# Will this change to a Trainium2 kernel pass its check?

The kernel runs 3 model parts in a row (fnetl, yuan, dsdec) on the 8 cores of one Trainium2 chip. It is written with Tile and Bass and kept as a source tree under src/, which a build step joins into one file. The check builds it, runs it in the instruction-level simulator with the race detector on, and compares the outputs with a reference. The source before the change passes.

## The change

~~~diff
--- a/src/schedule.py
+++ b/src/schedule.py
@@ -79,7 +79,9 @@
     nc = tc.nc
     def project():
         ex.wait(2)
-        oproj.run(tc, a, "b")
+        banks["x2"] = oproj.products(nc, a, "b")
+    def residual():
+        oproj.residual(nc, a, "b", banks["x2"])
         ex.send(3, a["y_xallb"][:], a["y_xb"][:], GATHER, "R p m t -> S p R m t")
         ex.send(4, a["y_stallb"][:], a["y_stb"][:], GATHER, "R p t -> S (R p) t")
     def stats():
@@ -88,7 +90,7 @@
         banks["rms"] = pool.tile([128, 256], F32, name="y_rmsb")
         nc.scalar.copy(banks["rms"][:], ymlp.rms(tc, a, pool, "b")[:])
     banks = {}
-    mlp = [project, stats] + [lambda i=i: ymlp.scale(tc, a, "b", banks["rms"], ymlp.SLOTS[4 * i : 4 * i + 4]) for i in range(4)]
+    mlp = [project, residual, stats] + [lambda i=i: ymlp.scale(tc, a, "b", banks["rms"], ymlp.SLOTS[4 * i : 4 * i + 4]) for i in range(4)]
     for j in range(6):
         mlp += [lambda j=j: ymlp.gate_b(tc, a, banks, j), lambda j=j: ymlp.up_b(tc, a, pool, banks, j)]
     return Filler(mlp + [lambda r=r, m=m: ymlp.down_b(tc, a, pipe, [r, r + 1], m) for m in range(2) for r in range(0, 8, 2)])
@@ -118,7 +120,7 @@
     keep_warm(nc, a, 8)
     s.advance("y_attn")
     ex.wait(0)
-    oproj.run(tc, a, "a")
+    oproj.residual(nc, a, "a", oproj.products(nc, a, "a"))
     ex.send(1, a["y_xalla"][:], a["y_xa"][:], GATHER, "R p m t -> S p R m t")
     ex.send(5, a["y_stalla"][:], a["y_sta"][:], GATHER, "R p t -> S (R p) t")
     attention.rest()
@@ -136,14 +138,15 @@
     ex.send(6, a["parts_in"][:], a["y_pa"][:], GATHER, "R p k t -> S p R k t")
     mlp.take(1)
     cached.take(4)
+    keep_warm(nc, a, 4)
     s.advance("y_down")
     ex.wait(6)
     s.gate("x3", a["parts_in"][:], "y_down")
 def dsdec(tc, a, s, ex, pool, cached, mlp):
     nc = tc.nc
-    query.enter(tc, a, pool, lambda: cached.take(4))
+    query.enter(tc, a, pool, lambda: (mlp.take(1), cached.take(3)))
     s.advance("d_in")
-    query.run(tc, a, lambda: cached.take(2))
+    query.run(tc, a, lambda: cached.take(3))
     ex.send(7, a["d_qrecv"][:], a["d_qsend"][:], TO_EACH, "R p S x -> S p R x")
     cached.rest()
     mlp.take(3)
@@ -192,19 +195,20 @@
     yplan.loads(s, ins)
     s.mark("x1")
     fplan.late_loads(s, ins)
-    yplan.attention_weights(s, ins)
+    yplan.attention_weights(s, ins, "q")
     s.mark("parts")
+    yplan.attention_weights(s, ins, "kv")
     yplan.output_weights(s, ins)
+    s.mark("y0")
     yplan.gate_weights(s, ins)
-    s.mark("y0")
     yplan.up_weights(s, ins)
-    dplan.latent_weights(s, ins)
     s.mark("x2")
     yplan.down_weights(s, ins)
+    dplan.latent_weights(s, ins)
     dplan.query_weights(s, ins)
     dplan.latents(s, ins, 0)
+    s.mark("x3")
     dplan.latents(s, ins, 1)
-    s.mark("x3")
     dplan.latents(s, ins, 2)
     dplan.ropes(s, ins)
     dplan.output(s, ins)
--- a/src/yuan/oproj.py
+++ b/src/yuan/oproj.py
@@ -1,12 +1,13 @@
 from src.common.base import ACT, ALU, P
 from src.common.pe import chain
 from src.yuan.config import GROUPS, HEADS
-def run(tc, a, g):
-    nc = tc.nc
-    lo, n = GROUPS[g]
-    bank = a.bank((P, 2, n))
+def products(nc, a, g):
+    bank = a.bank((P, 2, GROUPS[g][1]))
     for m in range(2):
         chain(nc, bank[:, m, :], ((a.at("y_wo", 2 * r + h)[:, m::2], a[f"y_mall{g}"][:, r, h, :]) for r in range(8) for h in range(HEADS)))
+    return bank
+def residual(nc, a, g, bank):
+    lo, n = GROUPS[g]
     nc.vector.tensor_tensor(a[f"y_x{g}"][:], bank[:], a["y_res"][:, :, lo : lo + n], ALU.add)
     nc.scalar.activation(a[f"y_sq{g}"][:], a[f"y_x{g}"][:], ACT.Square)
     total = a.bank((1, n))
--- a/src/yuan/plan.py
+++ b/src/yuan/plan.py
@@ -62,8 +62,8 @@
     for name, key in (("y_cos", "yuan_cos"), ("y_sin", "yuan_sin")):
         s.add(f"{name}_rows", ins[key][:256, :].rearrange("(t p) e -> p t e", p=P))
         s.add(f"{name}_rest", ins[key][256:, :])
-def attention_weights(s, ins):
-    for w in "qkv":
+def attention_weights(s, ins, which):
+    for w in which:
         src = ins[f"yuan_w_{w}"].rearrange("(h p k) n -> p h k n", h=2, p=P)
         for h in range(2):
             s.add(f"y_w{w}.{h}", src[:, h])
~~~

## Review

The diff alters src/schedule.py in several hunks: the order of the filler pieces, the take counts, the marks and the order of the weight loads. This read is to find out how advance, gate, mark, banks and Filler are used around those hunks in the unchanged file.

~~~text
$ cat -n src/schedule.py | sed -n '60,139p'
60	        consts.turn_blocks(tc, a)
61	        dtables.build(tc, a)
62	        tables.ropes(tc, a)
63	        for k in range(8):
64	            qkv.fold(tc, a, "y_wq", k)
65	        ffinish.run(tc, a, pool, gated_waits(s, ex, CHUNKS, "parts", fmlp.received(a, CHUNKS - 1), "f_down"))
66	        enter.scaled(tc, a, pool)
67	        ex.send(2 * CHUNKS, a["y_hall"][:], a["y_hsend"][:], GATHER, "R p k t -> S p R k t")
68	        enter.residual(tc, a)
69	        ex.send(2 * CHUNKS + 1, a["y_resin"][:].rearrange("p r m t -> p r (m t)"), a["y_rsend"][:].rearrange("p s d m t -> p (s d) (m t)"), TO_EACH, "R p S x -> S p R x")
70	        for w in "kv":
71	            for k in range(8):
72	                qkv.fold(tc, a, f"y_w{w}", k)
73	        for i in (0, 1):
74	            ex.wait(2 * CHUNKS + i)
75	        to_first(tc, ex, 2 * CHUNKS + 2, y0[:, :], lambda r: y0[80 * r : 80 * r + 80, :], a["f_y"][:])
76	    keep_warm(nc, a, 14)
77	    s.gate("y0", a["y_hall"][:], "f_out")
78	def mlp_pieces(tc, a, ex, pool, pipe):
79	    nc = tc.nc
80	    def project():
81	        ex.wait(2)
82	        oproj.run(tc, a, "b")
83	        ex.send(3, a["y_xallb"][:], a["y_xb"][:], GATHER, "R p m t -> S p R m t")
84	        ex.send(4, a["y_stallb"][:], a["y_stb"][:], GATHER, "R p t -> S (R p) t")
85	    def stats():
86	        ex.wait(3)
87	        ex.wait(4)
88	        banks["rms"] = pool.tile([128, 256], F32, name="y_rmsb")
89	        nc.scalar.copy(banks["rms"][:], ymlp.rms(tc, a, pool, "b")[:])
90	    banks = {}
91	    mlp = [project, stats] + [lambda i=i: ymlp.scale(tc, a, "b", banks["rms"], ymlp.SLOTS[4 * i : 4 * i + 4]) for i in range(4)]
92	    for j in range(6):
93	        mlp += [lambda j=j: ymlp.gate_b(tc, a, banks, j), lambda j=j: ymlp.up_b(tc, a, pool, banks, j)]
94	    return Filler(mlp + [lambda r=r, m=m: ymlp.down_b(tc, a, pipe, [r, r + 1], m) for m in range(2) for r in range(0, 8, 2)])
95	def bulk_send(a, ex, m):
96	    ex.send(m, a[f"y_recvb{m}"][:], a[f"y_partb{m}"][:], TO_EACH, "R p S t -> S p R t")
97	def bulk_rows(tc, a, ex, y1, outs):
98	    nc = tc.nc
99	    bulk_send(a, ex, 1)
100	    yfinish.tail(tc, a, outs[1])
101	    banks = yfinish.own(nc, a)
102	    for m in range(2):
103	        ex.wait(m)
104	        yfinish.add(nc, a, banks, m)
105	    yfinish.rows(nc, a, banks)
106	    to_first(tc, ex, 2, y1, lambda r: y1[r], a["y_rows"][:])
107	    with tc.If(nc.sync.partition_id() == 0):
108	        yfinish.store(tc, y1, outs[1])
109	def last_tokens(tc, a, s, ex, pool, cached, mlp):
110	    nc = tc.nc
111	    bulk = attend.Bulk(nc, a, pool)
112	    attention = Filler(bulk.pieces())
113	    bank = attend.last_scores(nc, a)
114	    bulk.scores(0)
115	    attend.last_mix(nc, a, attend.last_weights(nc, a, pool, bank))
116	    ex.send(0, a["y_malla"][:], a["y_mixa"][:], GATHER, "R p m t -> S p R m t")
117	    attention.take(3)
118	    keep_warm(nc, a, 8)
119	    s.advance("y_attn")
120	    ex.wait(0)
121	    oproj.run(tc, a, "a")
122	    ex.send(1, a["y_xalla"][:], a["y_xa"][:], GATHER, "R p m t -> S p R m t")
123	    ex.send(5, a["y_stalla"][:], a["y_sta"][:], GATHER, "R p t -> S (R p) t")
124	    attention.rest()
125	    ex.send(2, a["y_mallb"][:], a["y_mixb"][:], GATHER, "R p m t -> S p R m t")
126	    keep_warm(nc, a, 8)
127	    s.advance("y_o")
128	    ex.wait(1)
129	    ex.wait(5)
130	    s.gate("x2", a["y_xalla"][:], "y_o")
131	    ymlp.scale(tc, a, "a", ymlp.rms(tc, a, pool, "a"), ymlp.SLOTS)
132	    ymlp.gate_up_a(tc, a, pool)
133	    cached.take(1)
134	    s.advance("y_gu")
135	    ymlp.down_a(tc, a)
136	    ex.send(6, a["parts_in"][:], a["y_pa"][:], GATHER, "R p k t -> S p R k t")
137	    mlp.take(1)
138	    cached.take(4)
139	    s.advance("y_down")
~~~

Lines 78 to 94 show the pieces as a list and line 137 takes one of them before advance("y_down"), so the new products bank stays live past line 139. This read is to find out what the rest of src/schedule.py takes, marks and loads after line 139.

~~~text
$ cat -n src/schedule.py | sed -n '139,218p'
139	    s.advance("y_down")
140	    ex.wait(6)
141	    s.gate("x3", a["parts_in"][:], "y_down")
142	def dsdec(tc, a, s, ex, pool, cached, mlp):
143	    nc = tc.nc
144	    query.enter(tc, a, pool, lambda: cached.take(4))
145	    s.advance("d_in")
146	    query.run(tc, a, lambda: cached.take(2))
147	    ex.send(7, a["d_qrecv"][:], a["d_qsend"][:], TO_EACH, "R p S x -> S p R x")
148	    cached.rest()
149	    mlp.take(3)
150	    s.advance("d_q")
151	    ex.wait(7)
152	    s.gate("query", a["d_qrecv"][:], "d_q")
153	    dattend.gather_queries(nc, a)
154	    newkey.rows(tc, a, pool)
155	    banks = []
156	    for lo in (0, 512):
157	        dattend.scores(nc, a, banks, lo)
158	    newkey.columns(tc, a)
159	    dattend.scores(nc, a, banks, 1024)
160	    mlp.take(1)
161	    s.advance("d_kv")
162	    normalized(nc, pool, banks, ROWS, SCALE)
163	    mlp.take(3)
164	    s.advance("d_attn")
165	    dattend.context(nc, a)
166	    flat = a["d_ctx"][:].rearrange("p s k h -> p s (k h)")
167	    ex.send(8, a["d_ctxall"][:].rearrange("p r k h -> p r (k h)"), flat, TO_EACH, "R p S x -> S p R x")
168	    s.advance("d_ctx")
169	    mlp.take(3)
170	    ex.wait(8)
171	    s.gate("ctx", a["d_ctxall"][:], "d_ctx")
172	    output.mix(tc, a)
173	    ex.send(9, a["parts_in"][:], a["d_opart"][:], GATHER, "R p k t -> S p R k t")
174	    mlp.take(4)
175	    s.advance("d_mix")
176	    ex.wait(9)
177	    s.gate("x4", a["parts_in"][:], "d_mix")
178	def ends(tc, a, s, ex, pool, mlp, y1, outs):
179	    output.gate_up(tc, a, pool, lambda: mlp.take(5), lambda: mlp.take(1))
180	    s.advance("d_gu")
181	    output.down(tc, a)
182	    to_first(tc, ex, 3, a["d_pall"][:], lambda r: a["d_pall"][:, r], a["d_part"][:])
183	    mlp.take(len(mlp.pieces) - 4)
184	    bulk_send(a, ex, 0)
185	    mlp.rest()
186	    s.advance("d_down")
187	    bulk_rows(tc, a, ex, y1, outs)
188	    s.advance("b_rows")
189	    output.final(tc, a, outs[2])
190	def load_order(s, ins):
191	    fplan.loads(s, ins)
192	    yplan.loads(s, ins)
193	    s.mark("x1")
194	    fplan.late_loads(s, ins)
195	    yplan.attention_weights(s, ins)
196	    s.mark("parts")
197	    yplan.output_weights(s, ins)
198	    yplan.gate_weights(s, ins)
199	    s.mark("y0")
200	    yplan.up_weights(s, ins)
201	    dplan.latent_weights(s, ins)
202	    s.mark("x2")
203	    yplan.down_weights(s, ins)
204	    dplan.query_weights(s, ins)
205	    dplan.latents(s, ins, 0)
206	    dplan.latents(s, ins, 1)
207	    s.mark("x3")
208	    dplan.latents(s, ins, 2)
209	    dplan.ropes(s, ins)
210	    dplan.output(s, ins)
211	    s.mark("query")
212	    dplan.gate_weights(s, ins)
213	    s.mark("ctx")
214	    s.mark("x4")
215	    dplan.up_weights(s, ins)
216	    dplan.down_weights(s, ins)
217	def program(tc, ins, outs):
218	    nc = tc.nc
~~~

Read with the diff, lines 144 to 149 put the residual piece inside query.enter, and lines 190 to 216 have loads crossing marks. This grep, from the diff's a.bank, s.mark, s.gate and s.advance, is to find out where these methods and Filler are defined in src.

~~~text
$ grep -rnE 'def (bank|at|advance|gate|mark|add|take|rest|keep_warm|chain|scores_bank|free|issue|send|wait)\b|^class |psum|PSUM|space=|wait_until|(^|[^a-z_])bank\(' src
src/schedule.py:219:    with tc.tile_pool(name="arena", bufs=1) as sbuf, tc.tile_pool(name="banks", bufs=8, space=bass.MemoryType.PSUM) as psum, tc.tile_pool(name="small", bufs=2) as small, tc.tile_pool(name="work", bufs=1) as work:
src/schedule.py:221:        a = Arena(tc, make_plan(), sbuf, psum)
src/common/arena.py:8:class Buffer:
src/common/arena.py:17:class Plan:
src/common/arena.py:21:    def add(self, name, shape, first, last, dtype=BF16, parts=1, axis=1):
src/common/arena.py:45:class Arena:
src/common/arena.py:46:    def __init__(self, tc, plan, sbuf, psum):
src/common/arena.py:47:        self.tc, self.plan, self.sbuf, self.psum, self.tiles = tc, plan, sbuf, psum, {}
src/common/arena.py:53:    def at(self, name, k):
src/common/arena.py:63:    def bank(self, shape, dtype=F32, name="bank"):
src/common/arena.py:68:        return self.psum.tile(list(shape), dtype, name=name, tag="bank")
src/common/arena.py:69:class Scratch:
src/common/stream.py:3:class Load:
src/common/stream.py:6:class Stream:
src/common/stream.py:10:    def add(self, name, *pieces, clear=None):
src/common/stream.py:13:    def mark(self, name):
src/common/stream.py:15:    def advance(self, stage):
src/common/stream.py:19:    def gate(self, name, ap, stage):
src/common/stream.py:24:    def issue(self, load):
src/common/rows.py:5:        bank = a.bank((n, 8, P), BF16)
src/common/consts.py:40:    bank = arena.bank((P, 2, 24), BF16)
src/common/exchange.py:3:class Exchange:
src/common/exchange.py:6:    def send(self, i, out, src, kind, pattern):
src/common/exchange.py:8:    def wait(self, i):
src/common/pe.py:1:def chain(nc, out, pairs, first=True, last=True):
src/common/pe.py:10:def keep_warm(nc, a, n):
src/common/pe.py:11:    bank = a.bank((128, 4, 128))
src/common/pipeline.py:1:class Group:
src/common/pipeline.py:4:class Pipeline:
src/common/pipeline.py:43:    def take(pipe, out):
src/common/norms.py:10:    bank = a.bank((P, n))
src/common/ordering.py:1:class Filler:
src/common/ordering.py:4:    def add(self, *pieces):
src/common/ordering.py:6:    def take(self, n):
src/common/ordering.py:9:    def rest(self):
src/build.py:43:class Module:
src/fnetl/mlp.py:8:    banks = [[a.bank((P, 4, ROWS)) for _ in range(2)] for _ in range(HT)]
src/fnetl/mlp.py:24:            bank = a.bank((P, 4, ROWS))
src/fnetl/finish.py:7:    halves = [a.bank((P, 4, P)) for _ in range(2)]
src/fnetl/dft.py:8:        bank = a.bank((P, TT, ROWS), BF16)
(87 lines in all)
~~~

Line 219 shows the banks pool with bufs=8 and arena.py:68 gives every bank the one tag, so a held bank can meet the ring. This read, from arena.py:8 to 69, is to find out how bank slots are tagged and how buffers are laid out by stage.

~~~text
$ cat -n src/common/arena.py | sed -n '1,80p'
1	from src.common.base import BF16, F32, P
2	from src.common.places import PLACES
3	SBUF_BYTES = 188 * 1024
4	BANK_BYTES = 2048
5	BANKS = 8
6	def size_of(dtype):
7	    return 4 if dtype == F32 else 2
8	class Buffer:
9	    def __init__(self, name, shape, dtype, first, last):
10	        self.name, self.shape, self.dtype, self.first, self.last, self.at = name, list(shape), dtype, first, last, None
11	        n = size_of(dtype)
12	        for s in self.shape[1:]:
13	            n *= s
14	        self.bytes = (n + 63) // 64 * 64
15	    def meets(self, other):
16	        return self.first <= other.last and other.first <= self.last
17	class Plan:
18	    def __init__(self, stages):
19	        self.stages = {s: i for i, s in enumerate(stages)}
20	        self.buffers, self.parts = {}, {}
21	    def add(self, name, shape, first, last, dtype=BF16, parts=1, axis=1):
22	        assert name not in self.parts, name
23	        self.parts[name] = parts
24	        shape = list(shape)
25	        if parts > 1:
26	            assert shape[axis] % parts == 0
27	            shape[axis] //= parts
28	        for i in range(parts):
29	            one = f"{name}.{i}" if parts > 1 else name
30	            born = first[i] if isinstance(first, tuple) else first
31	            self.buffers[one] = Buffer(one, shape, dtype, self.stages[born], self.stages[last])
32	    def place(self):
33	        buffers = list(self.buffers.values())
34	        assert PLACES.keys() == self.buffers.keys(), sorted(PLACES.keys() ^ self.buffers.keys())
35	        for b in buffers:
36	            b.at = PLACES[b.name]
37	            assert b.at + b.bytes <= SBUF_BYTES, f"{b.name} ends at {b.at + b.bytes}"
38	        for i, b in enumerate(buffers):
39	            for o in buffers[:i]:
40	                assert not (b.meets(o) and b.at < o.at + o.bytes and o.at < b.at + b.bytes), f"{b.name} and {o.name} collide"
41	    def free_after(self, name):
42	        b = self.buffers[name]
43	        older = [o.last for o in self.buffers.values() if o is not b and o.at < b.at + b.bytes and b.at < o.at + o.bytes and o.last < b.first]
44	        return max(older, default=-1)
45	class Arena:
46	    def __init__(self, tc, plan, sbuf, psum):
47	        self.tc, self.plan, self.sbuf, self.psum, self.tiles = tc, plan, sbuf, psum, {}
48	    def __getitem__(self, name):
49	        if name not in self.tiles:
50	            b = self.plan.buffers[name]
51	            self.tiles[name] = self.sbuf.tile(b.shape, b.dtype, name=name, offset=b.at)
52	        return self.tiles[name]
53	    def at(self, name, k):
54	        parts = self.plan.parts[name]
55	        if parts == 1:
56	            return self[name][:, k]
57	        per = self.plan.buffers[f"{name}.0"].shape[1]
58	        return self[f"{name}.{k // per}"][:, k % per]
59	    def block(self, name, k, b, m):
60	        width = self.plan.buffers[f"{name}.0"].shape[2]
61	        lo = 256 * b % width + m
62	        return self[f"{name}.{256 * b // width}"][:, k, lo : lo + 255 : 2]
63	    def bank(self, shape, dtype=F32, name="bank"):
64	        n = 1
65	        for s in shape[1:]:
66	            n *= s
67	        assert n * size_of(dtype) <= BANK_BYTES and shape[0] <= P
68	        return self.psum.tile(list(shape), dtype, name=name, tag="bank")
69	class Scratch:
70	    def __init__(self, small, work):
71	        self.small, self.work = small, work
72	    def tile(self, shape, dtype, name):
73	        n = size_of(dtype)
74	        for s in shape[1:]:
75	            n *= s
76	        return (self.work if n > 1024 else self.small).tile(shape, dtype, name=name)
~~~

The grep placed Stream, with add, mark, advance, gate and issue, at stream.py:6 to 24, and the diff moves marks relative to the loads. This read is to find out when a load is issued relative to its mark and to its stage, and on which queue.

~~~text
$ cat -n src/common/stream.py | sed -n '1,60p'
1	from src.common.base import P
2	RING = 10
3	class Load:
4	    def __init__(self, name, pieces, clear):
5	        self.name, self.pieces, self.clear = name, pieces, clear
6	class Stream:
7	    def __init__(self, tc, arena):
8	        self.tc, self.nc, self.arena, self.queue, self.issued = tc, tc.nc, arena, [], 0
9	        self.ring = [tc.alloc_semaphore(f"stream_{i}") for i in range(RING)]
10	    def add(self, name, *pieces, clear=None):
11	        pieces = [q if isinstance(q, tuple) else (q, lambda t: t[:]) for q in pieces]
12	        self.queue.append(Load(name, pieces, clear))
13	    def mark(self, name):
14	        self.queue.append(name)
15	    def advance(self, stage):
16	        self.now = -1 if stage is None else self.arena.plan.stages[stage]
17	        while self.queue and not isinstance(self.queue[0], str) and self.arena.plan.free_after(self.queue[0].name) <= self.now:
18	            self.issue(self.queue.pop(0))
19	    def gate(self, name, ap, stage):
20	        assert self.queue[0] == name, self.queue[0]
21	        self.queue.pop(0)
22	        self.nc.sync.keepalive_nop([self.nc.sync.lower_ap(ap)])
23	        self.advance(stage)
24	    def issue(self, load):
25	        tile = self.arena[load.name]
26	        sem = self.ring[self.issued % RING]
27	        self.issued += 1
28	        if load.clear:
29	            self.nc.gpsimd.memset(load.clear(tile), 0.0)
30	        with self.tc.tile_critical(name=f"load_{self.issued}", done={(sem, 16 * len(load.pieces)): [tile]}):
31	            for src, dst in load.pieces:
32	                self.nc.sync.dma_start(out=dst(tile), in_=src).then_inc(sem, 16)
33	def by_block(s, ins, name, key, step):
34	    w = ins[key].rearrange("(b p m) n -> p b m n", p=P, m=2)
35	    for i in range(8 // step):
36	        pieces = [(w[:, i * step : (i + 1) * step, m, :], lambda t, m=m: t[:, m::2, :]) for m in range(2)]
37	        s.add(name if step == 8 else f"{name}.{i}", *pieces)
38	def by_columns(s, ins, name, key, tiles, parts):
39	    w = ins[key]
40	    rows, width = w.shape[0], 2048 // parts
41	    full = rows // P
42	    for i in range(parts):
43	        cols = slice(width * i, width * (i + 1))
44	        pieces = [(w[: P * full, cols].rearrange("(k p) n -> p k n", p=P), lambda t: t[:, :full, :])]
45	        clear, n = None, rows - P * full
46	        if n:
47	            pieces.append((w[P * full :, cols], lambda t, n=n: t[P - n :, full, :]))
48	            clear = lambda t, n=n: t[: P - n, full, :]
49	        s.add(f"{name}.{i}", *pieces, clear=clear)
~~~

arena.py:15 and 41 to 44 tie a buffer's overlap to stage ranges, and stream.py:15 to 23 issues loads in queue order, stopping at the first load not yet free or at a mark. This grep is to find out the planned first and last stages of y_res, y_wo, the latents and their weights.

~~~text
$ grep -rnE 'y_(res|wo|mallb|xb|sqb|stb|xallb|stallb|wd|wg|wu|down|gate|up|w[qkv]|w\{)\b.*p\.add|p(lan)?\.add\(|def stages|STAGES|^for .*add|cached = |Filler\(' src
src/schedule.py:20:STAGES = ("start", "f_dft", "f_up", "f_down", "f_out", "y_qkv", "y_attn", "y_o", "y_gu", "y_down",
src/schedule.py:24:    p = Plan(STAGES)
src/schedule.py:94:    return Filler(mlp + [lambda r=r, m=m: ymlp.down_b(tc, a, pipe, [r, r + 1], m) for m in range(2) for r in range(0, 8, 2)])
src/schedule.py:112:    attention = Filler(bulk.pieces())
src/schedule.py:241:            cached, mlp = Filler(cache.pieces(tc, a)), mlp_pieces(tc, a, ex, pool, pipe)
src/common/consts.py:11:    p.add("ident", (P, P), first, last)
src/common/consts.py:12:    p.add("ones", (P, P), first, last)
src/common/consts.py:13:    p.add("onesf", (P, P), first, last, F32)
src/common/consts.py:14:    p.add("power", (P, 1), first, last, F32)
src/common/consts.py:15:    p.add("vec_raw", (P, COLUMNS), first, "f_dft")
src/common/consts.py:16:    p.add("vec", (P, COLUMNS), first, last, F32)
src/common/consts.py:17:    p.add("vec_rows", (24, 256), first, "f_down")
src/common/consts.py:18:    p.add("vec_blocks", (P, 24, 2), first, last, F32)
src/fnetl/plan.py:11:    p.add("f_cos_t", (ROWS, T), "start", "f_dft")
src/fnetl/plan.py:12:    p.add("f_sin_t", (ROWS, T), "start", "f_dft")
src/fnetl/plan.py:13:    p.add("f_x", (P, TT, D), "start", "f_dft", parts=TT)
src/fnetl/plan.py:14:    p.add("f_own", (ROWS, D), "start", "f_dft")
src/fnetl/plan.py:15:    p.add("f_cos_d", (P, DT, D), "start", "f_dft", parts=4)
src/fnetl/plan.py:16:    p.add("f_sin_d", (P, DT, D), "start", "f_dft", parts=4)
src/fnetl/plan.py:17:    p.add("f_w_up", (P, DT, HIDC), "start", "f_up", parts=2)
src/fnetl/plan.py:18:    p.add("f_w_down", (P, HT, D), "start", "f_down", parts=2)
src/fnetl/plan.py:19:    p.add("f_g_b", (ROWS, D), "f_dft", "f_out")
src/fnetl/plan.py:20:    p.add("f_b_b", (ROWS, D), "f_dft", "f_out")
src/fnetl/plan.py:21:    p.add("f_turned", (P, TT, 2 * ROWS), "f_dft", "f_dft")
src/fnetl/plan.py:22:    p.add("f_mixed", (P, DT, 2 * ROWS), "f_dft", "f_dft")
src/fnetl/plan.py:23:    p.add("f_n", (ROWS, D), "f_dft", "f_dft")
src/fnetl/plan.py:24:    p.add("f_res", (P, DT * ROWS + PAD), "start", "f_out")
src/fnetl/plan.py:26:        p.add(f"f_xT{c}", (P, KC, ROWS), "f_dft", "f_down")
src/fnetl/plan.py:27:        p.add(f"f_all{c}", (P, 8, KC, ROWS), "f_dft", "f_up")
src/fnetl/plan.py:28:        p.add(f"f_part{c}", (P, 8, KC, ROWS), "f_down", "f_out")
src/fnetl/plan.py:29:        p.add(f"f_recv{c}", (P, 8 * KC * ROWS + PAD), "start", "f_out")
src/fnetl/plan.py:30:    p.add("f_hid", (P, HT, T), "f_up", "f_down")
src/fnetl/plan.py:31:    p.add("f_cen", (ROWS, D), "f_out", "f_out", F32)
src/fnetl/plan.py:32:    p.add("f_y", (ROWS, D), "f_out", "y_attn")
src/dsdec/plan.py:17:    p.add("d_lat", (P, B, ST, C), ("y_attn", "y_attn", "d_in"), "d_ctx", parts=B)
src/dsdec/plan.py:18:    p.add("d_latT", (P, B, CT, S), ("y_gu", "d_in", "d_q"), "d_attn", parts=B)
src/dsdec/plan.py:19:    p.add("d_rotn", (P, B, ST, ROT), "d_in", "d_q")
src/dsdec/plan.py:20:    p.add("d_rotT", (ROT, B, S), "d_q", "d_attn")
src/dsdec/plan.py:21:    p.add("d_wuk", (P, CT, HEADS, P), "f_out", "y_gu")
src/dsdec/plan.py:22:    p.add("d_wukT", (P, HEADS, C), "y_gu", "d_q")
(124 lines in all)
~~~

The result showed d_wuk ending at y_gu and d_latT parts starting at y_gu, d_in and d_q, but it was cut off before src/yuan/plan.py, so y_res and y_wo are not yet answered. This read, of a file in the diff, is to find out their last stages, and those of y_mallb and the gate and up weights.

~~~text
$ cat -n src/yuan/plan.py | sed -n '1,80p'
1	from src.common.base import BLOCK_AXES, F32, MESH, P
2	from src.common.stream import by_block, by_columns
3	from src.yuan.config import BULK, D, HEADS, HIDC, KT, NEXT, T, TOK
4	SPEC = {
5	    "yuan_w_q": (None, MESH),
6	    "yuan_w_k": (None, MESH),
7	    "yuan_w_v": (None, MESH),
8	    "yuan_w_o": (None, BLOCK_AXES),
9	    "yuan_w_gate": (None, MESH),
10	    "yuan_w_up": (None, MESH),
11	    "yuan_w_down": (MESH, None),
12	}
13	def buffers(p):
14	    for w in "qkv":
15	        p.add(f"y_w{w}", (P, KT, HEADS * P), "start", "y_qkv", parts=2)
16	    p.add("y_wo", (P, KT, 256), "start", "y_down", parts=2)
17	    p.add("y_wg", (P, KT, HIDC), "start", "d_mix", parts=4)
18	    p.add("y_wu", (P, KT, HIDC), "start", "d_mix", parts=4)
19	    p.add("y_wd", (P, 6, D), ("y_qkv", "y_qkv", "y_attn", "y_attn"), "d_down", parts=4, axis=2)
20	    for n in ("y_cos", "y_sin"):
21	        p.add(f"{n}_rows", (P, 2, 64), "start", "f_down")
22	        p.add(f"{n}_rest", (64, 64), "start", "f_down")
23	        p.add(n, (P, T), "f_down", "y_qkv")
24	    p.add("y_twice", (P, 3, 2, 64), "f_down", "f_down")
25	    p.add("y_rot", (P, P), "start", "y_qkv")
26	    p.add("y_mask", (P, P), "start", "y_o")
27	    p.add("y_n", (80, 1024), "f_out", "f_out")
28	    p.add("y_hsend", (P, 8, TOK), "f_out", "y_qkv")
29	    p.add("y_rsend", (P, 4, 2, 2, TOK), "f_out", "y_qkv")
30	    p.add("y_hall", (P, 8, 8, TOK), "f_dft", "y_qkv")
31	    p.add("y_resin", (P, 8, 2, TOK), "f_dft", "y_qkv")
32	    p.add("y_res", (P, 2, T), "y_qkv", "y_down")
33	    p.add("y_h", (P, 8, T), "y_qkv", "y_qkv")
34	    p.add("y_q", (P, HEADS, T), "y_qkv", "y_o")
35	    p.add("y_k", (P, HEADS, T), "y_qkv", "y_o")
36	    p.add("y_v", (P, 3, HEADS * P), "y_qkv", "y_o")
37	    p.add("y_pta", (P, 3, P), "y_attn", "y_attn")
38	    p.add("y_ptb", (P, HEADS, 2, 256), "y_attn", "y_o")
39	    p.add("y_mixa", (P, HEADS, 64), "y_attn", "y_gu")
40	    p.add("y_mixb", (P, HEADS, 256), "y_attn", "y_down")
41	    for g, n in (("a", 64), ("b", 256)):
42	        stage = {"a": "y_o", "b": "y_down"}[g]
43	        p.add(f"y_x{g}", (P, 2, n), stage, "b_rows")
44	        p.add(f"y_sq{g}", (P, 2, n), stage, stage)
45	        p.add(f"y_st{g}", (1, n), stage, {"a": "y_down", "b": "d_kv"}[g], F32)
46	    p.add("y_h2a", (P, 8, 2, 64), "y_gu", "y_gu")
47	    p.add("y_malla", (P, 8, HEADS, 64), "y_qkv", "y_down")
48	    p.add("y_mallb", (P, 8, HEADS, 256), "y_qkv", "y_down")
49	    p.add("y_xalla", (P, 8, 2, 64), "y_qkv", "d_mix")
50	    p.add("y_xallb", (P, 8, 2, 256), "y_qkv", "d_mix")
51	    p.add("y_stalla", (8, 64), "y_qkv", "d_mix", F32)
52	    p.add("y_stallb", (8, 256), "y_qkv", "d_mix", F32)
53	    p.add("parts_in", (P, 8, KT, NEXT), "y_qkv", "d_gu")
54	    p.add("y_hid", (P, 6, T), "y_gu", "d_down")
55	    p.add("y_pa", (P, KT, NEXT), "y_down", "d_q")
56	    for m in range(2):
57	        p.add(f"y_recvb{m}", (P, 8, BULK), "d_gu", "b_rows")
58	        p.add(f"y_partb{m}", (P, 8, BULK), "d_gu", "d_out")
59	    p.add("y_rows", (P, 3, 256), "b_rows", "b_rows")
60	    p.add("y_tail", (NEXT, D), "b_rows", "b_rows")
61	def loads(s, ins):
62	    for name, key in (("y_cos", "yuan_cos"), ("y_sin", "yuan_sin")):
63	        s.add(f"{name}_rows", ins[key][:256, :].rearrange("(t p) e -> p t e", p=P))
64	        s.add(f"{name}_rest", ins[key][256:, :])
65	def attention_weights(s, ins):
66	    for w in "qkv":
67	        src = ins[f"yuan_w_{w}"].rearrange("(h p k) n -> p h k n", h=2, p=P)
68	        for h in range(2):
69	            s.add(f"y_w{w}.{h}", src[:, h])
70	def output_weights(s, ins):
71	    src = ins["yuan_w_o"].rearrange("(k p) n -> p k n", p=P)
72	    for h in range(2):
73	        s.add(f"y_wo.{h}", src[:, 8 * h : 8 * h + 8])
74	def gate_weights(s, ins):
75	    by_block(s, ins, "y_wg", "yuan_w_gate", 2)
76	def up_weights(s, ins):
77	    by_block(s, ins, "y_wu", "yuan_w_up", 2)
78	def down_weights(s, ins):
79	    by_columns(s, ins, "y_wd", "yuan_w_down", 6, 4)
~~~

src/yuan/plan.py:32 and 44 end y_res and y_sqb at y_down, yet residual would now run inside query.enter; dsdec/plan.py:17 and 19 start d_lat.2 and d_rotn at d_in. This read, from the import in arena.py:2, is to find out which buffers lie on the bytes of y_res and y_sqb.

~~~text
$ cat -n src/common/places.py | sed -n '1,60p'
1	PLACES = {
2	    "d_qsend": 0, "d_pdiag": 0, "d_mix": 0, "y_partb0": 0, "y_wg.3": 576, "d_hid": 4736, "d_yT": 4736, "d_h4": 5056,
3	    "power": 6080, "f_w_up.1": 6144, "y_cos": 6144, "y_pta": 6144, "y_sta": 6144, "d_sq": 6144, "d_part": 6144,
4	    "y_sqa": 6400, "y_sqb": 6400, "d_rope_vec": 6784, "d_turn": 6848, "y_k": 6912, "d_wo.2": 6912, "d_x4": 6912,
5	    "y_twice": 7104, "y_sin": 8192, "y_mixa": 8192, "y_mixb": 8448, "d_y": 8448, "y_hsend": 8832, "d_x": 8960,
6	    "y_stalla": 9728, "y_rows": 9728, "d_qn": 9984, "d_krT": 9984, "d_newT": 10048, "d_qr": 10112, "d_krraw": 10112,
7	    "y_wg.0": 10240, "y_recvb0": 11264, "f_res": 15744, "y_malla": 15744, "d_wo.3": 15744, "y_tail": 16000,
8	    "f_recv2": 17152, "y_h": 17792, "y_wd.3": 17792, "f_sin_t": 19840, "f_b_b": 21120, "y_cos_rows": 23168,
9	    "f_cen": 23168, "y_sin_rest": 23424, "f_cos_d.3": 23552, "d_wq.0": 23936, "d_wg.0": 23936, "y_n": 27264,
10	    "f_xT0": 27648, "y_cos_rest": 27968, "vec_rows": 28096, "y_sin_rows": 28608, "d_rope_rows": 28864,
11	    "vec_raw": 29120, "f_g_b": 29312, "d_krrow": 29440, "d_wd.1": 29440, "d_lat.0": 30080, "y_wk.1": 31360,
12	    "f_recv1": 35456, "y_recvb1": 35584, "y_wg.2": 38272, "y_mask": 43776, "d_wukT": 43776, "d_wg.2": 43776,
13	    "f_all3": 44032, "f_part0": 44032, "y_q": 44032, "d_wq.1": 45824, "f_all2": 46592, "f_part1": 46592,
14	    "f_x.2": 49152, "f_hid": 49152, "d_wg.1": 49280, "f_n": 51200, "d_wkv": 51968, "f_cos_t": 53248, "y_rot": 54528,
15	    "y_wu.2": 54784, "d_pall": 54784, "f_x.4": 60288, "d_wuk": 60288, "d_wo.1": 60288, "onesf": 62336,
16	    "f_recv3": 62848, "y_v": 62848, "y_hid": 62848, "y_ptb": 64384, "f_xT2": 65536, "f_xT3": 65856, "f_xT1": 66176,
17	    "y_wu.3": 66688, "y_partb1": 66688, "f_turned": 72192, "y_stallb": 72192, "y_stb": 73216, "d_wg.3": 73216,
18	    "y_wo.0": 74240, "d_h": 74240, "d_rotn": 75008, "f_cos_d.1": 78336, "d_gc": 78336, "d_p": 78720, "d_opart": 78720,
19	    "d_rope": 79360, "f_part3": 79616, "y_pa": 79616, "y_xallb": 80832, "f_part2": 82176, "f_cos_d.2": 82432,
20	    "f_recv0": 86528, "y_res": 89024, "d_rotT": 89024, "d_pT": 89024, "d_wd.3": 89024, "f_mixed": 89216,
21	    "y_rsend": 90304, "y_h2a": 90304, "y_resin": 91776, "f_own": 93056, "f_y": 93056, "d_new": 95168,
22	    "d_which": 96192, "d_ql": 96256, "d_ctx": 96256, "f_cos_d.0": 97024, "y_xalla": 97024, "y_wd.0": 99072,
23	    "f_w_up.0": 101120, "f_sin_d.0": 105216, "y_wd.1": 105216, "f_w_down.1": 109312, "y_xb": 111360,
24	    "d_latT.1": 112384, "d_wu.0": 112384, "y_hall": 113408, "f_x.0": 118528, "vec": 120576, "d_pnew": 120768,
25	    "y_wk.0": 120960, "y_wd.2": 120960, "f_x.3": 125056, "y_wu.0": 127104, "ones": 132608, "f_x.1": 132864,
26	    "d_wo.0": 132864, "vec_blocks": 134912, "y_wu.1": 135104, "f_all1": 140608, "d_wuv": 140608, "d_qrecv": 142656,
27	    "ident": 143232, "y_wg.1": 143488, "f_sin_d.2": 148992, "y_xa": 148992, "y_mallb": 149248, "d_lat.2": 149248,
28	    "d_wd.2": 149248, "f_w_down.0": 153088, "f_sin_d.3": 157184, "d_ctxall": 157440, "parts_in": 157824,
29	    "f_all0": 161280, "y_wv.1": 163968, "d_lat.1": 163968, "d_wd.0": 163968, "y_wq.1": 168064, "d_qrp": 172160,
30	    "d_wu.2": 172160, "y_wq.0": 172352, "d_latT.2": 172352, "y_wo.1": 176448, "d_wu.1": 177664, "f_sin_d.1": 180544,
31	    "d_latT.0": 180544, "d_wu.3": 183168, "y_wv.0": 184640,
32	}
~~~

places.py:4 puts y_sqb at 6400, and its 1024 bytes (2 times 256 times 2, yuan/plan.py:44) end at 7424; d_sq at 6144, d_rope_vec at 6784 and d_turn at 6848 may lie inside. This grep is to find out who uses those names, and where the passed callback runs, in src/dsdec.

~~~text
$ grep -rnE 'd_sq\b|d_rope_vec|d_turn\b|d_rotT|\bbetween\b|filler|fill\(|meanwhile|def |lambda|d_lat\b|NEXT =|d_wuk"' src/dsdec
src/dsdec/query.py:5:def enter(tc, a, pool, meanwhile):
src/dsdec/query.py:15:    rms_columns(nc, a, pool, a["d_x"][:], a["d_h"][:], "dsdec_g_a", meanwhile)
src/dsdec/query.py:16:def run(tc, a, meanwhile):
src/dsdec/query.py:26:    meanwhile()
src/dsdec/output.py:7:def mix(tc, a):
src/dsdec/output.py:19:def gate_up(tc, a, pool, first, second):
src/dsdec/output.py:32:def down(tc, a):
src/dsdec/output.py:38:def final(tc, a, out):
src/dsdec/tables.py:4:def load(nc, queue, a, ins):
src/dsdec/tables.py:7:def build(tc, a):
src/dsdec/tables.py:9:    turn, rope, vec = a["d_turn"], a["d_rope"], a["d_rope_vec"]
src/dsdec/newkey.py:6:def rows(tc, a, pool):
src/dsdec/newkey.py:20:def columns(tc, a):
src/dsdec/plan.py:16:def buffers(p):
src/dsdec/plan.py:17:    p.add("d_lat", (P, B, ST, C), ("y_attn", "y_attn", "d_in"), "d_ctx", parts=B)
src/dsdec/plan.py:20:    p.add("d_rotT", (ROT, B, S), "d_q", "d_attn")
src/dsdec/plan.py:21:    p.add("d_wuk", (P, CT, HEADS, P), "f_out", "y_gu")
src/dsdec/plan.py:32:    p.add("d_turn", (P, P), "f_down", "f_down")
src/dsdec/plan.py:34:    p.add("d_rope_vec", (P, 2), "f_down", "f_down", F32)
src/dsdec/plan.py:36:    p.add("d_sq", (P, KT, T), "d_in", "d_gu")
src/dsdec/plan.py:65:def latents(s, ins, b):
src/dsdec/plan.py:66:    s.add(f"d_lat.{b}", (ins["dsdec_lat_past"][b].rearrange("(t p) c -> p t c", p=P), lambda x: x[:, 0]))
src/dsdec/plan.py:67:def ropes(s, ins):
src/dsdec/plan.py:68:    s.add("d_rotn", *[(ins["dsdec_rot_past"][b].rearrange("(t p) c -> p t c", p=P), lambda x, b=b: x[:, b]) for b in range(B)])
src/dsdec/plan.py:69:def latent_weights(s, ins):
src/dsdec/plan.py:70:    s.add("d_wuk", ins["dsdec_w_uk"].rearrange("(p k) h e -> p k h e", p=P))
src/dsdec/plan.py:72:def query_weights(s, ins):
src/dsdec/plan.py:75:    s.add("d_wkv", (w, lambda t: t[:, : KT * KVC].rearrange("p (b x) -> p b x", b=8)), clear=lambda t: t[:, KT * KVC :])
src/dsdec/plan.py:77:def output(s, ins):
src/dsdec/plan.py:79:def gate_weights(s, ins):
src/dsdec/plan.py:81:def up_weights(s, ins):
src/dsdec/plan.py:83:def down_weights(s, ins):
src/dsdec/normed.py:6:def rms_columns(nc, a, pool, x, out, gain, meanwhile):
src/dsdec/normed.py:7:    nc.scalar.activation(a["d_sq"][:], x, ACT.Square)
src/dsdec/normed.py:9:    chain(nc, total[:], ((a["d_sq"][:, k, :], a["ones"][:, 0:1]) for k in range(KT)))
src/dsdec/normed.py:15:    meanwhile()
src/dsdec/cache.py:4:def latents(tc, a, b, c):
src/dsdec/cache.py:8:        flip(nc, bank[:, t, :], a.at("d_lat", b)[:, t, c::CT], a["ident"][:])
src/dsdec/cache.py:11:def ropes(tc, a, b):
src/dsdec/cache.py:16:    nc.vector.tensor_copy(a["d_rotT"][:, b, :].rearrange("p (t s) -> p t s", t=ST), bank[:])
(51 lines in all)
~~~

The grep answered that d_turn and d_rope_vec end at f_down, while d_sq (dsdec/plan.py:36) runs from d_in to d_gu and normed.py:7 and 9 write and read it before meanwhile at line 15. This read is to find out how many banks precede that callback and what follows it.

~~~text
$ cat -n src/dsdec/normed.py | sed -n '1,60p'
1	from src.common.base import ACT, ALU, F32, P
2	from src.common.consts import EPS, columns
3	from src.common.norms import rsqrt, spread
4	from src.common.pe import chain
5	from src.dsdec.config import D, KT, T
6	def rms_columns(nc, a, pool, x, out, gain, meanwhile):
7	    nc.scalar.activation(a["d_sq"][:], x, ACT.Square)
8	    total = a.bank((T, 1))
9	    chain(nc, total[:], ((a["d_sq"][:, k, :], a["ones"][:, 0:1]) for k in range(KT)))
10	    scaled = pool.tile([P, KT, T], F32, name="d_scaled")
11	    g = columns(a, gain).unsqueeze(2).to_broadcast([P, KT, T])
12	    nc.vector.tensor_tensor(scaled[:], x, g, ALU.mult)
13	    r = pool.tile([T, 1], F32, name="d_rms")
14	    rsqrt(nc, a, r[:], total[:], 1.0 / D, EPS)
15	    meanwhile()
16	    everywhere = spread(nc, a, pool, r, T)
17	    nc.vector.tensor_tensor(out, scaled[:], everywhere[:].unsqueeze(1).to_broadcast([P, KT, T]), ALU.mult)
~~~

normed.py allocates one bank, at line 8, before meanwhile at line 15; whether rsqrt allocates any was not shown. From rms_columns, KT and T there, this grep is to find out the size of d_sq, whether rms_columns is called again after query.enter, and how many banks query.py and cache.py allocate.

~~~text
$ grep -rnE 'rms_columns\(|^[A-Z, ]+ = |a\.bank\(|^from src.*config|def (pieces|latents|ropes|enter|run|gate_up|keys|flip)|return \[|residual\(' src/dsdec
src/dsdec/query.py:3:from src.dsdec.config import B, CT, HEADS, KT, KVC, QCOLS, ROT, T
src/dsdec/query.py:5:def enter(tc, a, pool, meanwhile):
src/dsdec/query.py:7:    bank = a.bank((P, KT, T))
src/dsdec/query.py:15:    rms_columns(nc, a, pool, a["d_x"][:], a["d_h"][:], "dsdec_g_a", meanwhile)
src/dsdec/query.py:16:def run(tc, a, meanwhile):
src/dsdec/query.py:18:    bank = a.bank((P, 5, T))
src/dsdec/query.py:27:    turned = a.bank((ROT, HEADS, T))
src/dsdec/query.py:32:    latent = a.bank((P, CT, HEADS, T))
src/dsdec/config.py:1:T = 24
src/dsdec/config.py:2:D = 2048
src/dsdec/config.py:3:KT = D // 128
src/dsdec/config.py:4:B = 3
src/dsdec/config.py:5:S = 1024
src/dsdec/config.py:6:ST = S // 128
src/dsdec/config.py:7:C = 512
src/dsdec/config.py:8:CT = C // 128
src/dsdec/config.py:9:ROT = 64
src/dsdec/config.py:10:HEADS = 2
src/dsdec/config.py:11:HIDC = 5472 // 8
src/dsdec/config.py:12:HID = (0, 128, 256, 384, 512, HIDC - 128)
src/dsdec/config.py:13:TWICE = 640 - HID[5]
src/dsdec/config.py:14:SCALE = 0.072168784
src/dsdec/config.py:15:ROWS = 96
src/dsdec/config.py:16:KVC = (C + ROT) // 8
src/dsdec/config.py:17:QCOLS = CT * HEADS * B + HEADS * B
src/dsdec/config.py:18:SEND = QCOLS + B
src/dsdec/output.py:5:from src.dsdec.config import B, CT, HEADS, HID, KT, T
src/dsdec/output.py:9:    bank = a.bank((P, HEADS, T))
src/dsdec/output.py:15:    part = a.bank((P, KT, T))
src/dsdec/output.py:19:def gate_up(tc, a, pool, first, second):
src/dsdec/output.py:21:    bank = a.bank((P, KT, T))
src/dsdec/output.py:25:    rms_columns(nc, a, pool, a["d_x4"][:], a["d_h4"][:], "dsdec_g_m", first)
src/dsdec/output.py:26:    banks = [a.bank((P, 6, T)) for _ in range(2)]
src/dsdec/output.py:34:    part = a.bank((P, KT, T))
src/dsdec/output.py:40:    bank = a.bank((P, KT, T))
src/dsdec/tables.py:13:    bank = a.bank((P, 2), BF16)
src/dsdec/newkey.py:5:from src.dsdec.config import B, C, CT, KVC, QCOLS, ROT
src/dsdec/newkey.py:8:    bank = a.bank((B, 8, KVC), BF16)
src/dsdec/newkey.py:22:    bank = a.bank((P, CT + 1, 4), BF16)
src/dsdec/newkey.py:28:    key = a.bank((ROT, B))
(59 lines in all)
~~~

config.py gives d_sq 16 times 24 times 2, or 768 bytes, from 6144 to 6912, overlapping y_sqb from 6400; output.py:25 calls rms_columns again. The bank counts of cache.py and rsqrt stayed unprinted. This grep is to find out what Tile does when a tile at an explicit offset overlaps one used later.

~~~text
$ grep -rnE 'overlap|offset=|released|use.after|slot.*(wait|free|deadlock)|deadlock' docs
(library or docs, not printed)
~~~

02-tile.md:48, to which the grep pointed, says in a matched line cut before its end that offset tiles may overlap and that a first write waits on tiles written earlier on those bytes; likely that means their release after the last use. Does the changed kernel stop on the d_sq and y_sqb cycle?

## Verdict

1. oproj.run is split: products stays at schedule.py:137, while residual moves into query.enter's callback, after advance("y_down") at line 139.
2. yuan/plan.py:44 ends y_sqb at y_down. places.py:4 puts it at 6400, so 1024 bytes reach 7424. d_sq (dsdec/plan.py:36, d_in to d_gu) starts at 6144; 16*24*2 = 768 bytes reach 6912. The two share 6400 to 6912. The old order wrote and read y_sqb before d_sq was first written.
3. Now normed.py:7 writes d_sq, line 9 reads it, and line 15 calls residual, whose Square activation writes y_sqb. By 02-tile.md:48 that first write waits on d_sq, likely for its release. But output.py:25 calls rms_columns again, so the scalar engine's Square writes d_sq later. That later Square stands behind the y_sqb Square in program order. It also reads d_x4, placed at 6912 inside y_sqb, which likely waits on y_sqb. The cycle closes; this risk weighs most.
4. y_mallb and y_wo are read by products, before the x3 gate that admits d_lat.2 and d_rotn: closed. y_res shares 89024 with d_rotT; the cached writer's order was not read, open.
5. The held bank against the eight slots (schedule.py:219), latents 1 after x3, and d_wuk behind y_wd at cached.take(1) are open: cache.py's pieces were not read.
6. Outcome: deadlock.

Forecast: deadlock.

## The check

~~~text
tile_stack_fnetl_yuan_dsdec.py: 40 modules, 1544 lines
E   concourse.bass_interp.DeadlockException: Deadlock detected!
E   Tile d_pall_2847 (needed by I-2848, InstMemset from src/schedule.py:250) is waiting for a slot of tag 'offset=54784 bytes=6144 bufs=1 align_bytes=32' of pool 'arena' (bufs=1); live tiles on the bytes of that tag's free slots: d_wo.1_1984, y_wu.2_1161.
E   Tile y_sqb_2049 (needed by I-2050, InstActivation from src/yuan/oproj.py:12) is waiting for a slot of tag 'offset=6400 bytes=1024 bufs=1 align_bytes=32' of pool 'arena' (bufs=1); live tiles on the bytes of that tag's free slots: d_sq_2023, d_wo.2_1989.
E   If tiles on the same bytes must be live at the same time, give one of them other bytes, for example with offset= or a larger ring window.
Core 0 deadlocked waiting for tile slot d_pall_2847 (space=SB, bytes=786432, tag=Some("offset=54784 bytes=6144 bufs=1 align_bytes=32_arena_95")) in I-2848
Core 0 deadlocked waiting for tile slot y_sqb_2049 (space=SB, bytes=131072, tag=Some("offset=6400 bytes=1024 bufs=1 align_bytes=32_arena_95")) in I-2050
(cores stuck: [0]; every core's waits and its program are in check.log)
1 failed
~~~

## Finding the cause

The run deadlocked at the build: y_sqb_2049 waits for its slot at 6400 while d_sq_2023 and d_wo.2_1989 hold those bytes, so d_wo.2 blocks it too. This read, from the d_sq line at dsdec/plan.py:36, is to find out the stages of d_wo, d_sq and the other dsdec buffers alive at d_in.

~~~text
$ cat -n src/dsdec/plan.py | sed -n '14,90p'
14	    "dsdec_w_down": (MESH, None),
15	}
16	def buffers(p):
17	    p.add("d_lat", (P, B, ST, C), ("y_attn", "y_attn", "d_in"), "d_ctx", parts=B)
18	    p.add("d_latT", (P, B, CT, S), ("y_gu", "d_in", "d_q"), "d_attn", parts=B)
19	    p.add("d_rotn", (P, B, ST, ROT), "d_in", "d_q")
20	    p.add("d_rotT", (ROT, B, S), "d_q", "d_attn")
21	    p.add("d_wuk", (P, CT, HEADS, P), "f_out", "y_gu")
22	    p.add("d_wukT", (P, HEADS, C), "y_gu", "d_q")
23	    p.add("d_wuv", (P, CT, HEADS, P), "f_out", "d_mix")
24	    p.add("d_wq", (P, KT, HEADS * 192), "y_qkv", "d_q", parts=2)
25	    p.add("d_wkv", (P, KT * KVC + P - KVC), "y_qkv", "d_q")
26	    p.add("d_gc", (B, C), "f_out", "d_kv")
27	    p.add("d_wo", (P, HEADS, D), "d_in", "d_mix", parts=4, axis=2)
28	    p.add("d_wg", (P, KT, HIDC), ("d_kv", "d_kv", "d_attn", "d_attn"), "d_gu", parts=4)
29	    p.add("d_wu", (P, KT, HIDC), "d_ctx", "d_gu", parts=4)
30	    p.add("d_wd", (P, 6, D), "d_mix", "d_down", parts=4, axis=2)
31	    p.add("d_rope", (P, P), "f_down", "d_kv")
32	    p.add("d_turn", (P, P), "f_down", "f_down")
33	    p.add("d_rope_rows", (2, 4, 32), "start", "f_down")
34	    p.add("d_rope_vec", (P, 2), "f_down", "f_down", F32)
35	    p.add("d_x", (P, KT, T), "d_in", "b_rows")
36	    p.add("d_sq", (P, KT, T), "d_in", "d_gu")
37	    p.add("d_h", (P, KT, T), "d_in", "d_kv")
38	    p.add("d_qn", (P, HEADS, T), "d_q", "d_q")
39	    p.add("d_qr", (P, T), "d_q", "d_q")
40	    p.add("d_qsend", (P, 8, SEND), "start", "d_attn")
41	    p.add("d_qrecv", (P, 8, SEND), "y_qkv", "d_attn")
42	    p.add("d_krrow", (B, ROT), "d_kv", "d_kv")
43	    p.add("d_newT", (P, CT, B), "d_kv", "d_attn")
44	    p.add("d_new", (P, C), "start", "d_ctx")
45	    p.add("d_krT", (ROT, B), "d_kv", "d_attn")
46	    p.add("d_krraw", (ROT, B), "d_kv", "d_kv")
47	    p.add("d_ql", (P, B, CT, 32), "start", "d_attn")
48	    p.add("d_qrp", (ROT, B, 32), "start", "d_attn")
49	    p.add("d_p", (ROWS, S + 1), "d_attn", "d_ctx")
50	    p.add("d_pT", (P, ST, ROWS), "d_ctx", "d_ctx")
51	    p.add("d_pdiag", (ROWS, ROWS), "d_ctx", "d_ctx")
52	    p.add("d_pnew", (P, ROWS), "start", "d_ctx")
53	    p.add("d_which", (ROWS, B), "start", "d_ctx")
54	    p.add("d_ctx", (P, 8, CT * B, 2), "d_ctx", "d_gu")
55	    p.add("d_ctxall", (P, 8, CT * B, 2), "y_qkv", "d_mix")
56	    p.add("d_mix", (P, HEADS, T), "d_mix", "d_mix")
57	    p.add("d_opart", (P, KT, T), "d_mix", "d_down")
58	    p.add("d_x4", (P, KT, T), "d_gu", "d_out", F32)
59	    p.add("d_h4", (P, KT, T), "d_gu", "d_gu")
60	    p.add("d_hid", (P, 6, T), "d_gu", "d_down")
61	    p.add("d_part", (P, KT, T), "d_down", "d_out")
62	    p.add("d_pall", (P, 8, KT, T), "d_gu", "d_out")
63	    p.add("d_yT", (P, KT, T), "d_out", "d_out")
64	    p.add("d_y", (T, D), "d_out", "d_out")
65	def latents(s, ins, b):
66	    s.add(f"d_lat.{b}", (ins["dsdec_lat_past"][b].rearrange("(t p) c -> p t c", p=P), lambda x: x[:, 0]))
67	def ropes(s, ins):
68	    s.add("d_rotn", *[(ins["dsdec_rot_past"][b].rearrange("(t p) c -> p t c", p=P), lambda x, b=b: x[:, b]) for b in range(B)])
69	def latent_weights(s, ins):
70	    s.add("d_wuk", ins["dsdec_w_uk"].rearrange("(p k) h e -> p k h e", p=P))
71	    s.add("d_wuv", ins["dsdec_w_uv"].rearrange("(p k) h e -> p k h e", p=P))
72	def query_weights(s, ins):
73	    by_block(s, ins, "d_wq", "dsdec_w_q", 4)
74	    w = ins["dsdec_w_kv"].rearrange("(b p m) n -> p b (m n)", p=P, m=2)
75	    s.add("d_wkv", (w, lambda t: t[:, : KT * KVC].rearrange("p (b x) -> p b x", b=8)), clear=lambda t: t[:, KT * KVC :])
76	    s.add("d_gc", ins["dsdec_g_c"].rearrange("(o d) -> o d", o=1).to_broadcast([B, C]))
77	def output(s, ins):
78	    by_columns(s, ins, "d_wo", "dsdec_w_o", 2, 4)
79	def gate_weights(s, ins):
80	    by_block(s, ins, "d_wg", "dsdec_w_gate", 2)
81	def up_weights(s, ins):
82	    by_block(s, ins, "d_wu", "dsdec_w_up", 2)
83	def down_weights(s, ins):
84	    by_columns(s, ins, "d_wd", "dsdec_w_down", 6, 4)
~~~

The message's y_sqb instruction comes from oproj.py:12, and schedule.py:20 starts the STAGES tuple that was cut at y_down. This read is to find out the full order of stages and the buffers that make_plan adds itself.

~~~text
$ cat -n src/schedule.py | sed -n '18,60p'
18	from src.yuan import attend, enter, finish as yfinish, mlp as ymlp, oproj, qkv, tables
19	from src.yuan import plan as yplan
20	STAGES = ("start", "f_dft", "f_up", "f_down", "f_out", "y_qkv", "y_attn", "y_o", "y_gu", "y_down",
21	          "d_in", "d_q", "d_kv", "d_attn", "d_ctx", "d_mix", "d_gu", "d_down", "b_rows", "d_out", "end")
22	GATHER, TO_EACH = "repeat", "rearrange"
23	def make_plan():
24	    p = Plan(STAGES)
25	    consts.plan(p, "start", "end")
26	    fplan.buffers(p)
27	    yplan.buffers(p)
28	    dplan.buffers(p)
29	    p.place()
30	    return p
31	def gated_waits(s, ex, first, mark, ap, stage):
32	    def last():
33	        ex.wait(first + CHUNKS - 1)
34	        s.gate(mark, ap, stage)
35	    return [lambda c=c: ex.wait(first + c) for c in range(CHUNKS - 1)] + [last]
36	def fnetl(tc, a, s, pool, pipe, y0):
37	    nc = tc.nc
38	    outs_of = [a[f"f_all{c}"][:] for c in range(CHUNKS)] + [fmlp.received(a, c) for c in range(CHUNKS)]
39	    outs_of += [a["y_hall"][:], a["y_resin"][:], y0[:, :]]
40	    with exchange(tc, outs_of, len(outs_of)) as ex:
41	        dft.turn_tables(nc, a)
42	        dft.mix_positions(nc, a)
43	        halves = dft.mix_features(nc, a)
44	        consts.widen(tc, a)
45	        dft.norm(nc, a, pool, halves)
46	        for c in range(CHUNKS):
47	            dft.turn_norm(nc, a, c)
48	            ex.send(c, a[f"f_all{c}"][:], a[f"f_xT{c}"][:], GATHER, "R p k t -> S p R k t")
49	        dft.residual(nc, a)
50	        s.advance("f_dft")
51	        keep_warm(nc, a, 11)
52	        fmlp.up(tc, a, gated_waits(s, ex, 0, "x1", a[f"f_all{CHUNKS - 1}"][:], "f_dft"))
53	        s.advance("f_up")
54	        tables.masks(tc, a)
55	        for c in range(CHUNKS):
56	            fmlp.down(tc, a, pipe, c)
57	            flat = a[f"f_part{c}"][:].rearrange("p s k t -> p s (k t)")
58	            ex.send(CHUNKS + c, fmlp.received(a, c), flat, TO_EACH, "R p S x -> S p R x")
59	        s.advance("f_down")
60	        consts.turn_blocks(tc, a)
~~~

normed.py:15 ran the callback in query.enter, where the residual piece now lies, and query.py:7 allocated one bank before it. This read is to find out what query.enter and query.run touch before, around and after their callbacks, and how many times each callback runs.

~~~text
$ cat -n src/dsdec/query.py | sed -n '1,50p'
1	from src.common.base import P, block_of
2	from src.common.pe import chain, weave
3	from src.dsdec.config import B, CT, HEADS, KT, KVC, QCOLS, ROT, T
4	from src.dsdec.normed import rms_columns
5	def enter(tc, a, pool, meanwhile):
6	    nc = tc.nc
7	    bank = a.bank((P, KT, T))
8	    steps = []
9	    for r in range(8):
10	        b = block_of(r)
11	        steps.append((bank[:, 2 * b : 2 * b + 2, :], a["ident"][:], a["y_xalla"][:, r, :, 40:], r == 0))
12	    steps += [(bank[:], a["ident"][:], a["parts_in"][:, r, :, :], False) for r in range(8)]
13	    weave(nc, steps)
14	    nc.vector.tensor_copy(a["d_x"][:], bank[:])
15	    rms_columns(nc, a, pool, a["d_x"][:], a["d_h"][:], "dsdec_g_a", meanwhile)
16	def run(tc, a, meanwhile):
17	    nc = tc.nc
18	    bank = a.bank((P, 5, T))
19	    for i, lo in enumerate((0, P, 192, 256)):
20	        chain(nc, bank[:, i, :], ((a.at("d_wq", k)[:, lo : lo + P], a["d_h"][:, k, :]) for k in range(KT)))
21	    chain(nc, bank[:, 4, :], ((a["d_wkv"][:, KVC * k : KVC * k + P], a["d_h"][:, k, :]) for k in range(KT)))
22	    nc.vector.tensor_copy(a["d_qn"][:], bank[:, 0:3:2, :])
23	    for h in range(HEADS):
24	        nc.scalar.copy(a["d_qr"][ROT * h : ROT * (h + 1), :], bank[ROT * h : ROT * (h + 1), 1 + 2 * h, :])
25	    nc.vector.tensor_copy(a["d_qsend"][:KVC, :, QCOLS:], bank[:KVC, 4, :].rearrange("p (s b) -> p s b", b=B))
26	    meanwhile()
27	    turned = a.bank((ROT, HEADS, T))
28	    for h in range(HEADS):
29	        chain(nc, turned[:, h, :], [(a["d_rope"][:, ROT * h : ROT * (h + 1)], a["d_qr"][:])])
30	    out = a["d_qsend"][:ROT, :, CT * HEADS * B : QCOLS].rearrange("p s (h b) -> p h s b", b=B)
31	    nc.scalar.copy(out, turned[:].rearrange("p h (s b) -> p h s b", b=B))
32	    latent = a.bank((P, CT, HEADS, T))
33	    for c in range(CT):
34	        for h in range(HEADS):
35	            chain(nc, latent[:, c, h, :], [(a["d_wukT"][:, h, c * P : (c + 1) * P], a["d_qn"][:, h, :])])
36	    out = a["d_qsend"][:, :, : CT * HEADS * B].rearrange("p s (k b) -> p k s b", b=B)
37	    nc.vector.tensor_copy(out, latent[:].rearrange("p c h (s b) -> p (c h) s b", b=B))
~~~

The bank count and the latent reads of the cached pieces stayed open in the forecast, since the grep was cut before cache.py's banks. This read is to find out how many pieces there are, which latent each one reads and how many banks each one allocates.

~~~text
$ cat -n src/dsdec/cache.py | sed -n '1,40p'
1	from src.common.base import BF16, P
2	from src.common.pe import flip
3	from src.dsdec.config import B, CT, HEADS, ROT, ST
4	def latents(tc, a, b, c):
5	    nc = tc.nc
6	    bank = a.bank((P, ST, P), BF16)
7	    for t in range(ST):
8	        flip(nc, bank[:, t, :], a.at("d_lat", b)[:, t, c::CT], a["ident"][:])
9	    out = a.at("d_latT", b)[:, c, :].rearrange("p (t s) -> p t s", t=ST)
10	    (nc.vector.tensor_copy if c % 2 else nc.scalar.copy)(out, bank[:])
11	def ropes(tc, a, b):
12	    nc = tc.nc
13	    bank = a.bank((ROT, ST, P), BF16)
14	    for t in range(ST):
15	        flip(nc, bank[:, t, :], a["d_rotn"][:, b, t, :], a["ident"][:])
16	    nc.vector.tensor_copy(a["d_rotT"][:, b, :].rearrange("p (t s) -> p t s", t=ST), bank[:])
17	def up_keys(tc, a):
18	    nc = tc.nc
19	    bank = a.bank((P, HEADS, CT, P), BF16)
20	    for h in range(HEADS):
21	        for c in range(CT):
22	            flip(nc, bank[:, h, c, :], a["d_wuk"][:, c, h, :], a["ident"][:])
23	    nc.scalar.copy(a["d_wukT"][:].rearrange("p h (c e) -> p h c e", c=CT), bank[:])
24	def pieces(tc, a):
25	    out = [lambda: up_keys(tc, a)] + [lambda b=b, c=c: latents(tc, a, b, c) for b in range(B) for c in range(CT)]
26	    return out + [lambda b=b: ropes(tc, a, b) for b in range(B)]
~~~

plan.py:27 puts d_wo at d_in and cache.py allocates one bank per piece, so x2, four latents, keep_warm and the banks of query.py:7 and normed.py:8 make eight. This grep, from y_sqb and y_res, is to find out their readers and writers over src and the T, TOK and GROUPS values.

~~~text
$ grep -rnE 'y_sq|y_res"|y_rsend|y_h2a|GROUPS = |^(T|TOK|NEXT|BULK|HIDC|KT|D|HEADS)\b.* = |a\.bank\(.*n\)\)|d_rotT|def rsqrt|def spread' src
src/schedule.py:69:        ex.send(2 * CHUNKS + 1, a["y_resin"][:].rearrange("p r m t -> p r (m t)"), a["y_rsend"][:].rearrange("p s d m t -> p (s d) (m t)"), TO_EACH, "R p S x -> S p R x")
src/common/places.py:4:    "y_sqa": 6400, "y_sqb": 6400, "d_rope_vec": 6784, "d_turn": 6848, "y_k": 6912, "d_wo.2": 6912, "d_x4": 6912,
src/common/places.py:20:    "f_recv0": 86528, "y_res": 89024, "d_rotT": 89024, "d_pT": 89024, "d_wd.3": 89024, "f_mixed": 89216,
src/common/places.py:21:    "y_rsend": 90304, "y_h2a": 90304, "y_resin": 91776, "f_own": 93056, "f_y": 93056, "d_new": 95168,
src/common/norms.py:3:def rsqrt(nc, a, out, value, scale, eps):
src/common/norms.py:9:def spread(nc, a, pool, r, n):
src/common/norms.py:10:    bank = a.bank((P, n))
src/fnetl/config.py:1:T = 640
src/fnetl/config.py:2:D = 1024
src/fnetl/config.py:5:HIDC = HID // 8
src/dsdec/config.py:1:T = 24
src/dsdec/config.py:2:D = 2048
src/dsdec/config.py:3:KT = D // 128
src/dsdec/config.py:10:HEADS = 2
src/dsdec/config.py:11:HIDC = 5472 // 8
src/dsdec/plan.py:20:    p.add("d_rotT", (ROT, B, S), "d_q", "d_attn")
src/dsdec/cache.py:16:    nc.vector.tensor_copy(a["d_rotT"][:, b, :].rearrange("p (t s) -> p t s", t=ST), bank[:])
src/dsdec/attend.py:18:                query, keys = a["d_qrp"][:, b, :], a["d_rotT"][:, b, lo : lo + n] if n > 1 else a["d_krT"][:, b : b + 1]
src/dsdec/attend.py:22:    bank = a.bank((ROWS, n))
src/yuan/config.py:1:T = 320
src/yuan/config.py:2:D = 2048
src/yuan/config.py:3:KT = D // 128
src/yuan/config.py:4:HEADS = 2
src/yuan/config.py:6:HIDC = 5504 // 8
src/yuan/config.py:8:TOK = T // 8
src/yuan/config.py:13:NEXT = 24
src/yuan/config.py:14:BULK = T - NEXT
src/yuan/config.py:15:GROUPS = {"a": (256, 64), "b": (0, 256)}
src/yuan/mlp.py:8:H2 = {"a": "y_h2a", "b": "y_xallb"}
src/yuan/plan.py:29:    p.add("y_rsend", (P, 4, 2, 2, TOK), "f_out", "y_qkv")
src/yuan/plan.py:32:    p.add("y_res", (P, 2, T), "y_qkv", "y_down")
src/yuan/plan.py:44:        p.add(f"y_sq{g}", (P, 2, n), stage, stage)
src/yuan/plan.py:46:    p.add("y_h2a", (P, 8, 2, 64), "y_gu", "y_gu")
src/yuan/enter.py:23:        nc.vector.tensor_copy(a["y_rsend"][:, s, 0, :, :], odd)
src/yuan/enter.py:24:        nc.scalar.copy(a["y_rsend"][:, s, 1, :, :], odd)
src/yuan/qkv.py:46:    nc.gpsimd.tensor_copy(a["y_res"][:].rearrange("p m (r t) -> p m r t", r=8), a["y_resin"][:].rearrange("p r m t -> p m r t"))
src/yuan/oproj.py:11:    nc.vector.tensor_tensor(a[f"y_x{g}"][:], bank[:], a["y_res"][:, :, lo : lo + n], ALU.add)
src/yuan/oproj.py:12:    nc.scalar.activation(a[f"y_sq{g}"][:], a[f"y_x{g}"][:], ACT.Square)
src/yuan/oproj.py:13:    total = a.bank((1, n))
src/yuan/oproj.py:14:    chain(nc, total[:], ((a["ones"][:, 0:1], a[f"y_sq{g}"][:, m, :]) for m in range(2)))
~~~

The grep showed every y_sqb access at oproj.py:12 and 14, y_res 1280 bytes long (T = 320), so 89024 ends at 90304. At d_in d_sq spans 6144 to 6912 and d_wo.2 starts at 6912; d_rotT at 89024 first lives at d_q. Does moving y_sqb to 90304, with the stages matching residual, let the check pass?

The message names y_sqb_2049, written at oproj.py:12, waiting on d_sq_2023 and d_wo.2_1989. The change splits oproj.run in src/yuan/oproj.py and, in schedule.py, moves residual from before advance("y_down") into query.enter's callback, stage d_in, while plan.py:44 still ends y_sqb at y_down. places.py puts y_sqb at 6400 to 7424; d_sq (768 bytes) at 6144 to 6912 and d_wo.2 at 6912 share it and are planned from d_in. By normed.py:15 both are live: d_wo.2 was issued by the stream and d_sq was written at normed.py:7. d_sq is used again by rms_columns at output.py:25, whose Square reads d_x4, placed at 6912 inside y_sqb and first written after y_sqb, so its slot never frees. The waiting d_pall_2847, held by d_wo.1 and y_wu.2, is likely a consequence. y_res has the same stale last stage.

~~~diff
--- a/src/common/places.py
+++ b/src/common/places.py
@@ -1,7 +1,7 @@
 PLACES = {
     "d_qsend": 0, "d_pdiag": 0, "d_mix": 0, "y_partb0": 0, "y_wg.3": 576, "d_hid": 4736, "d_yT": 4736, "d_h4": 5056,
     "power": 6080, "f_w_up.1": 6144, "y_cos": 6144, "y_pta": 6144, "y_sta": 6144, "d_sq": 6144, "d_part": 6144,
-    "y_sqa": 6400, "y_sqb": 6400, "d_rope_vec": 6784, "d_turn": 6848, "y_k": 6912, "d_wo.2": 6912, "d_x4": 6912,
+    "y_sqa": 6400, "y_sqb": 90304, "d_rope_vec": 6784, "d_turn": 6848, "y_k": 6912, "d_wo.2": 6912, "d_x4": 6912,
     "y_twice": 7104, "y_sin": 8192, "y_mixa": 8192, "y_mixb": 8448, "d_y": 8448, "y_hsend": 8832, "d_x": 8960,
     "y_stalla": 9728, "y_rows": 9728, "d_qn": 9984, "d_krT": 9984, "d_newT": 10048, "d_qr": 10112, "d_krraw": 10112,
     "y_wg.0": 10240, "y_recvb0": 11264, "f_res": 15744, "y_malla": 15744, "d_wo.3": 15744, "y_tail": 16000,
--- a/src/yuan/plan.py
+++ b/src/yuan/plan.py
@@ -29,7 +29,7 @@
     p.add("y_rsend", (P, 4, 2, 2, TOK), "f_out", "y_qkv")
     p.add("y_hall", (P, 8, 8, TOK), "f_dft", "y_qkv")
     p.add("y_resin", (P, 8, 2, TOK), "f_dft", "y_qkv")
-    p.add("y_res", (P, 2, T), "y_qkv", "y_down")
+    p.add("y_res", (P, 2, T), "y_qkv", "d_in")
     p.add("y_h", (P, 8, T), "y_qkv", "y_qkv")
     p.add("y_q", (P, HEADS, T), "y_qkv", "y_o")
     p.add("y_k", (P, HEADS, T), "y_qkv", "y_o")
@@ -41,7 +41,7 @@
     for g, n in (("a", 64), ("b", 256)):
         stage = {"a": "y_o", "b": "y_down"}[g]
         p.add(f"y_x{g}", (P, 2, n), stage, "b_rows")
-        p.add(f"y_sq{g}", (P, 2, n), stage, stage)
+        p.add(f"y_sq{g}", (P, 2, n), stage, {"a": "y_o", "b": "d_in"}[g])
         p.add(f"y_st{g}", (1, n), stage, {"a": "y_down", "b": "d_kv"}[g], F32)
     p.add("y_h2a", (P, 8, 2, 64), "y_gu", "y_gu")
     p.add("y_malla", (P, 8, HEADS, 64), "y_qkv", "y_down")
~~~

The kernel is likely to build and pass: y_sqb occupies 90304 to 91328, which y_h2a leaves at y_gu and d_rotT takes at d_q, and y_res ends at 90304. The residual bank, the ninth, likely finds the slot of x2 freed.

~~~text
tile_stack_fnetl_yuan_dsdec.py: 40 modules, 1544 lines
Relative error of output 0 in the simulator: 3.906e-03
Relative error of output 1 in the simulator: 7.314e-03
Relative error of output 2 in the simulator: 7.977e-03
1 passed
~~~

The fix was run again with one part left out at a time (lines of the changed kernel):
- src/common/places.py:4: needed; without it: E   AssertionError: d_wo.2 and y_sqb collide
- src/yuan/plan.py:32: not needed, the check passes without it.
- src/yuan/plan.py:44: not needed, the check passes without it.

What is left of the fix, which passes:

~~~diff
--- a/src/common/places.py
+++ b/src/common/places.py
@@ -1,7 +1,7 @@
 PLACES = {
     "d_qsend": 0, "d_pdiag": 0, "d_mix": 0, "y_partb0": 0, "y_wg.3": 576, "d_hid": 4736, "d_yT": 4736, "d_h4": 5056,
     "power": 6080, "f_w_up.1": 6144, "y_cos": 6144, "y_pta": 6144, "y_sta": 6144, "d_sq": 6144, "d_part": 6144,
-    "y_sqa": 6400, "y_sqb": 6400, "d_rope_vec": 6784, "d_turn": 6848, "y_k": 6912, "d_wo.2": 6912, "d_x4": 6912,
+    "y_sqa": 6400, "y_sqb": 90304, "d_rope_vec": 6784, "d_turn": 6848, "y_k": 6912, "d_wo.2": 6912, "d_x4": 6912,
     "y_twice": 7104, "y_sin": 8192, "y_mixa": 8192, "y_mixb": 8448, "d_y": 8448, "y_hsend": 8832, "d_x": 8960,
     "y_stalla": 9728, "y_rows": 9728, "d_qn": 9984, "d_krT": 9984, "d_newT": 10048, "d_qr": 10112, "d_krraw": 10112,
     "y_wg.0": 10240, "y_recvb0": 11264, "f_res": 15744, "y_malla": 15744, "d_wo.3": 15744, "y_tail": 16000,
~~~

## Why

The change moves the group b residual from before advance("y_down") in src/schedule.py into query.enter's callback. By then src/dsdec/normed.py:7 has written d_sq, which rms_columns, called again at src/dsdec/output.py:25, writes later in program order. places.py put y_sqb at 6400 to 7424, across d_sq (6144 to 6912) and d_wo.2 (from 6912). Tile's scheduler deadlocked at the build: y_sqb_2049, from oproj.py:12, waited for its slot while d_sq_2023 and d_wo.2_1989 were live. Moving y_sqb alone to 90304 passed. That move left both tiles' bytes at once, so the runs do not isolate which of them sufficed to block it.

In these runs the residual's y_sqb failed when first written while d_sq and d_wo.2 were live on its bytes, and held when written and read before d_sq's first write, or when placed on other bytes.

Read before the verdict: src/schedule.py:60-139, src/schedule.py:139-218, src/common/arena.py:1-80, src/common/stream.py:1-60, src/yuan/plan.py:1-80, src/common/places.py:1-60, src/dsdec/normed.py:1-60.
